# Will this change to a Trainium2 kernel pass its check?

The kernel runs 3 model parts in a row (commandr, nemotron, minicpmd) on the 8 cores of one Trainium2 chip. It is written with Tile and Bass and kept as a source tree under src/, which a build step joins into one file. The check builds it, runs it in the instruction-level simulator with the race detector on, and compares the outputs with a reference. The source before the change passes.

## The change

~~~diff
--- a/src/commandr/plan.py
+++ b/src/commandr/plan.py
@@ -49,8 +49,6 @@
         + [(f"c.{part}.wide", TT * P * 2, "start", "c.qkv") for part in ("cos", "sin")],
     ),
     **pack(LOW + 69, [("c.ynat", TT * OWN * P * 2, "c.sum", "c.write")]),
-    **pack(LOW + 12, [("c.all0", CORES * OWN * P * 2, "c.write", "n.hand")]),
-    **pack(LOW + 22, [("c.all1", CORES * OWN * P * 2, "c.write", "n.hand")]),
-    **pack(LOW, [("c.all2", CORES * OWN * P * 2, "c.write", "n.hand")]),
+    **pack(LOW, [("c.all", TT * CORES * OWN * P * 2, "c.write", "n.hand")]),
 }
 
--- a/src/commandr/write.py
+++ b/src/commandr/write.py
@@ -1,5 +1,5 @@
-from src.commandr.config import OWN, TT
-from src.common import transpose
+from src.commandr.config import D, OWN, TT
+from src.common import root, transpose
 from src.common.hw import BF, CORES, P
 def flips(k, b, banks):
     b.ynat = k.arena.get("c.ynat", [P, TT, OWN, P], BF)
@@ -11,9 +11,13 @@
             box.append(transpose.blocks(k, "yflip", banks[tt % len(banks)], src, P))
         jobs.append((0.4, start, lambda tt=tt, box=box: k.nc.scalar.copy(out=b.ynat[:, tt, :, :], in_=box[0][:])))
     return jobs
-def pairs(k, b):
-    b.full = [k.arena.get(f"c.all{tt}", [P, OWN, CORES, P], BF) for tt in range(TT)]
-    return [(b.full[tt][:, j, :, :], b.ynat[:, tt, j, :]) for tt in range(TT) for j in range(OWN)]
-def save(k, b, out, tt):
-    k.nc.sync.dma_start(out=out[tt * P : (tt + 1) * P, :], in_=b.full[tt][:].rearrange("p j r d -> p (j r d)"), cond=k.root)
+def send(k, b):
+    b.full = k.arena.get("c.all", [P, CORES, TT * OWN * P], BF)
+    root.send(k, b.full[:], b.ynat[:].rearrange("p t j d -> p (t j d)"))
+def save(k, b, out):
+    src = b.full[:].rearrange("p r (t j d) -> p r t j d", t=TT, d=P)
+    for tt in range(TT):
+        for j in range(OWN):
+            dst = out[tt * P : (tt + 1) * P, j * D // OWN : (j + 1) * D // OWN].rearrange("p (r d) -> p r d", d=P)
+            k.nc.sync.dma_start(out=dst, in_=src[:, :, tt, j, :], cond=k.root)
 
--- a/src/common/plan.py
+++ b/src/common/plan.py
@@ -1,5 +1,5 @@
 from src.common.hw import KB, P
-CONST, LOW, RING, TOP = 0, 12, 84, 207
+CONST, LOW, RING, TOP = 0, 12, 87, 207
 def pack(base, rows):
     out, at = {}, int(base * KB)
     for name, size, first, last in rows:
--- a/src/common/root.py
+++ b/src/common/root.py
@@ -12,20 +12,18 @@
 def engines(arm, sender):
     first = arm.logical - arm.logical % CORES
     return get_dma_mask_from_physical(physical(first + sender, arm.node_id_4), physical(first, arm.node_id_4))
-def send(k, pairs):
+def send(k, dst, src):
     tc = k.tc
-    outs = [dst for dst, _ in pairs]
-    with tc.collective(replica_groups=GROUP, shared_outs=outs, sems=1, stream="root", alternate_barrier_sems=True) as cc:
+    with tc.collective(replica_groups=GROUP, shared_outs=[dst], sems=1, stream="root", alternate_barrier_sems=True) as cc:
         (recv,) = cc.sems
         for arm in tc.SwitchCoreId([mybir.EngineType.Pool], n=SLOTS * TRN2_NUM_CORES_PER_NODE):
             rank = arm.logical % CORES
             target = PhysicalAddress.from_phys(physical(arm.logical - rank, arm.node_id_4))
-            for dst, src in pairs:
-                cc.remote_dma(
-                    dst[:, rank, :], src, remote_sem=recv, pid=target.pnc, routing_id=target.rid,
-                    dma_engine_mask=engines(arm, rank),
-                )
+            cc.remote_dma(
+                dst[:, rank, :], src, remote_sem=recv, pid=target.pnc, routing_id=target.rid,
+                dma_engine_mask=engines(arm, rank),
+            )
             if rank == 0:
                 total = sum(bin(engines(arm, r)).count("1") for r in range(CORES))
-                cc.wait_inc(recv, total * len(pairs), acquire=outs)
+                cc.wait_inc(recv, total, acquire=[dst])
 
--- a/src/nemotron/plan.py
+++ b/src/nemotron/plan.py
@@ -55,10 +55,10 @@
             ("n.next", OWN * NEXT * 2, "n.up", "n.hand"),
         ],
     ),
-    **pack(LOW + 9, [("n.own1", ROWS * 4, "n.attn", "n.sum")]),
+    **pack(LOW + 72, [("n.own1", ROWS * 4, "n.attn", "n.sum")]),
     **pack(LOW + 43.25, [("n.send", ROWS * 2, "n.attn", "n.norm2")]),
     **pack(LOW, [("n.recvB", KT * LATE * 2, "n.sum", "n.sum")]),
     **pack(LOW + 20, [("n.ynat", TT * OWN * P * 2, "n.sum", "n.write")]),
-    **pack(LOW + 8, [(f"n.out{t}", CORES * OWN * P * 2, "n.write", "n.write") for t in range(TT)]),
+    **pack(LOW + 8, [("n.out", TT * CORES * OWN * P * 2, "n.write", "n.write")]),
 }
 
--- a/src/nemotron/write.py
+++ b/src/nemotron/write.py
@@ -1,4 +1,4 @@
-from src.common import handover, transpose
+from src.common import handover, root, transpose
 from src.common.exchange import Round
 from src.common.hw import ALU, BF, CORES, P
 from src.nemotron.config import LATE, NEXT, OWN, TOKENS, TT
@@ -18,11 +18,14 @@
         rows = min(P, TOKENS - t * P)
         ps = transpose.blocks(k, "nflip", bank, [b.yT[:, j, t * P : t * P + rows] for j in range(OWN)], rows)
         k.nc.scalar.copy(out=b.ynat[0:rows, t, :, :], in_=ps[:])
-def pairs(k, b):
-    b.full = [k.arena.get(f"n.out{t}", [P, OWN, CORES, P], BF) for t in range(TT)]
-    return [(b.full[t][:, j, :, :], b.ynat[:, t, j, :]) for t in range(TT) for j in range(OWN)]
-def save(k, b, out, t):
-    rows = min(P, TOKENS - t * P)
-    src = b.full[t][0:rows, :, :, :].rearrange("p j r d -> p (j r d)")
-    k.nc.sync.dma_start(out=out[t * P : t * P + rows, :], in_=src, cond=k.root)
+def send(k, b):
+    b.full = k.arena.get("n.out", [P, CORES, TT * OWN * P], BF)
+    root.send(k, b.full[:], b.ynat[:].rearrange("p t j d -> p (t j d)"))
+def save(k, b, out):
+    src = b.full[:].rearrange("p r (t j d) -> p r t j d", t=TT, d=P)
+    for t in range(TT):
+        rows = min(P, TOKENS - t * P)
+        for j in range(OWN):
+            dst = out[t * P : t * P + rows, j * CORES * P : (j + 1) * CORES * P].rearrange("p (r d) -> p r d", d=P)
+            k.nc.sync.dma_start(out=dst, in_=src[0:rows, :, t, j, :], cond=k.root)
 
--- a/src/schedule.py
+++ b/src/schedule.py
@@ -4,9 +4,8 @@
 from src.commandr import loads as c_loads
 from src.commandr import write as c_write
 from src.commandr.config import OWN as C_OWN
-from src.commandr.config import TT
 from src.commandr.plan import BUFFERS as COMMANDR
-from src.common import norms, root, rope
+from src.common import norms, rope
 from src.common.arena import Arena
 from src.common.consts import Consts
 from src.common.filler import Filler
@@ -25,7 +24,6 @@
 from src.nemotron import mlp as n_mlp
 from src.nemotron import write as n_write
 from src.nemotron.config import EPS, NEXT, OWN, TOKENS
-from src.nemotron.config import TT as N_TT
 from src.nemotron.plan import BUFFERS as NEMOTRON
 def setup(tc, ins, outs, stack):
     k = SimpleNamespace(tc=tc, nc=tc.nc, ins=ins, outs=outs)
@@ -81,10 +79,9 @@
             commandr.add_up(k, c, 3, (6,))
             filler.add(c_write.flips(k, c, (5,)))
             filler.drain()
-            root.send(k, c_write.pairs(k, c))
+            c_write.send(k, c)
         def save():
-            for tt in range(TT):
-                c_write.save(k, c, outs[0], tt)
+            c_write.save(k, c, outs[0])
             minicpmd.prepare(k, m)
             filler.add(queries.absorb_weights(k, m, 6))
             filler.add(n_mlp.down_rest(k, n, (6, 7)))
@@ -106,10 +103,5 @@
         def turn_rest():
             n_write.add(k, n, (6, 7))
             n_write.flip(k, n, 6)
-        def to_root():
-            root.send(k, n_write.pairs(k, n))
-        def saves():
-            for t in range(N_TT):
-                n_write.save(k, n, outs[1], t)
-        minicpmd.finish(k, m, (turn_rest, to_root, saves))
+        minicpmd.finish(k, m, (turn_rest, lambda: n_write.send(k, n), lambda: n_write.save(k, n, outs[1])))
 
~~~

## Review

The diff joins the c.all tiles in one at LOW and the n.out tiles in one at the unchanged LOW+8, moves n.own1 in the arena and raises RING from 84 to 87. This first look, taken from the hunk in src/commandr/plan.py, is to find which buffers lie near LOW and RING on the commandr side and over which stages they live.

~~~text
$ cat -n src/commandr/plan.py | sed -n '1,60p'
1	from src.commandr.config import FT, HEADS, KT, OWN, TOKENS, TT
2	from src.common.hw import CORES, P
3	from src.common.plan import CONST, LOW, pack
4	BUFFERS = {
5	    **pack(
6	        CONST + 2,
7	        [
8	            ("c.columns", KT * 4, "start", "end"),
9	            ("c.cos", TOKENS * 2, "start", "end"),
10	            ("c.sin", TOKENS * 2, "start", "end"),
11	            ("c.stats", 1024, "start", "c.qkv"),
12	        ],
13	    ),
14	    **pack(LOW, [("c.hT", KT * TOKENS * 2, "start", "c.ffn")]),
15	    **pack(LOW, [(f"c.{name}{i}", CORES * TOKENS * 2, "c.out0", "c.sum") for i in range(2) for name in ("part", "recv")]),
16	    **pack(
17	        LOW + 24,
18	        [
19	            ("c.qraw", HEADS * TOKENS * 2, "start", "c.attn"),
20	            ("c.kraw", TOKENS * 2, "start", "c.attn"),
21	            ("c.qT", HEADS * TOKENS * 2, "start", "c.attn"),
22	            ("c.kT", TOKENS * 2, "start", "c.attn"),
23	            ("c.v", TT * P * 2, "start", "c.attn"),
24	            ("c.p0", TOKENS * 2, "start", "c.attn"),
25	            ("c.p1", TOKENS * 2, "start", "c.attn"),
26	            ("c.pT0", TT * TOKENS * 2, "start", "c.attn"),
27	            ("c.pT1", TT * TOKENS * 2, "start", "c.attn"),
28	            ("c.soft", 96, "start", "c.attn"),
29	            ("c.rtmp", HEADS * P * 4, "start", "c.attn"),
30	            ("c.ktmp", P * 4, "start", "c.attn"),
31	            ("c.gate0", TOKENS * 4, "start", "c.ffn"),
32	            ("c.gate1", TOKENS * 4, "start", "c.ffn"),
33	        ],
34	    ),
35	    **pack(
36	        LOW + 45,
37	        [
38	            ("c.mixT", HEADS * TOKENS * 2, "start", "c.out1"),
39	            ("c.hidT", FT * TOKENS * 2, "start", "c.out1"),
40	            ("c.xcol", TT * OWN * P * 2, "start", "c.ffn"),
41	            ("c.xT", OWN * TOKENS * 2, "start", "c.sum"),
42	        ],
43	    ),
44	    **pack(LOW + 59.25, [("c.yT", OWN * TOKENS * 2, "c.out0", "c.write")]),
45	    **pack(
46	        LOW + 59.25,
47	        [("c.rows", P * 2, "start", "c.qkv")]
48	        + [(f"c.{part}.table", TT * 64 * 2, "start", "c.qkv") for part in ("cos", "sin")]
49	        + [(f"c.{part}.wide", TT * P * 2, "start", "c.qkv") for part in ("cos", "sin")],
50	    ),
51	    **pack(LOW + 69, [("c.ynat", TT * OWN * P * 2, "c.sum", "c.write")]),
52	    **pack(LOW + 12, [("c.all0", CORES * OWN * P * 2, "c.write", "n.hand")]),
53	    **pack(LOW + 22, [("c.all1", CORES * OWN * P * 2, "c.write", "n.hand")]),
54	    **pack(LOW, [("c.all2", CORES * OWN * P * 2, "c.write", "n.hand")]),
55	}
~~~

That look showed c.ynat at LOW+69 from c.sum to c.write, c.part and c.recv from LOW until c.sum, and the three old c.all tiles. The diff also moves n.own1 to LOW+72 and joins the n.out tiles at LOW+8, so which nemotron buffers and stage ranges surround those places?

~~~text
$ cat -n src/nemotron/plan.py | sed -n '1,66p'
1	from src.common.hw import CORES, P
2	from src.common.plan import CONST, LOW, pack
3	from src.nemotron.config import HEADS, KT, LATE, NEXT, OWN, TOKENS, TT, UT
4	ROWS = OWN * TOKENS
5	WIDE = KT * TOKENS * 2
6	BUFFERS = {
7	    **pack(CONST + 6.5, [("n.columns", 4 * KT * 4, "start", "end"), ("n.cos", TOKENS * 2, "start", "end"), ("n.sin", TOKENS * 2, "start", "end")]),
8	    **pack(
9	        LOW + 65,
10	        [("n.rows", P * 2, "start", "c.ffn")]
11	        + [(f"n.{part}.table", TT * 32 * 2, "start", "c.ffn") for part in ("cos", "sin")]
12	        + [(f"n.{part}.wide", TT * P * 2, "start", "c.ffn") for part in ("cos", "sin")],
13	    ),
14	    **pack(LOW + 24, [("n.x0", WIDE, "c.out0", "n.norm1")]),
15	    **pack(
16	        LOW + 24,
17	        [
18	            ("n.qraw", HEADS * TOKENS * 2, "c.out1", "n.attn"),
19	            ("n.kraw", TOKENS * 2, "c.out1", "n.attn"),
20	            ("n.qT", HEADS * TOKENS * 2, "c.out1", "n.attn"),
21	            ("n.kT", TOKENS * 2, "c.out1", "n.attn"),
22	            ("n.v", TT * P * 2, "c.out1", "n.attn"),
23	            ("n.pA", HEADS * P * 2, "c.out1", "n.attn"),
24	            ("n.pB", HEADS * TOKENS * 2, "c.out1", "n.attn"),
25	            ("n.pTA", HEADS * TOKENS * 2, "c.out1", "n.attn"),
26	            ("n.pTB", HEADS * 64 * 2, "c.out1", "n.attn"),
27	            ("n.vraw", TOKENS * 2, "c.out1", "n.attn"),
28	            ("n.soft", 64, "c.out1", "n.attn"),
29	            ("n.rtmp", 2 * TOKENS * 4, "c.out1", "n.attn"),
30	        ],
31	    ),
32	    **pack(LOW, [("n.x1", WIDE, "n.qkv", "n.norm2")]),
33	    **pack(LOW + 33, [("n.h", WIDE, "n.norm1", "n.qkv")]),
34	    **pack(LOW + 33, [("n.h2", WIDE, "n.norm2", "n.up")]),
35	    **pack(LOW + 33, [("n.partB", KT * LATE * 2, "n.down", "n.sum")]),
36	    **pack(LOW + 42, [("n.mixT", HEADS * TOKENS * 2, "n.norm1", "n.proj")]),
37	    **pack(LOW + 33, [("n.mixed", WIDE, "n.attn", "n.proj")]),
38	    **pack(
39	        LOW + 62.25,
40	        [
41	            ("n.sq", OWN * TOKENS * 4, "c.out0", "n.norm2"),
42	            ("n.mine", 2 * TOKENS * 4, "c.out0", "n.norm2"),
43	            ("n.all", 2 * TOKENS * 4, "c.out0", "n.norm2"),
44	            ("n.mean", TOKENS * 4, "c.out0", "n.norm2"),
45	            ("n.rstd", TOKENS * 4, "c.out0", "n.norm2"),
46	        ],
47	    ),
48	    **pack(
49	        LOW + 45,
50	        [
51	            ("n.hid", UT * TOKENS * 2, "n.up", "n.down"),
52	            ("n.partA", KT * NEXT * 2, "n.up", "n.hand"),
53	            ("n.recvA", KT * NEXT * 2, "n.up", "n.hand"),
54	            ("n.yT", ROWS * 2, "n.up", "m.mix"),
55	            ("n.next", OWN * NEXT * 2, "n.up", "n.hand"),
56	        ],
57	    ),
58	    **pack(LOW + 9, [("n.own1", ROWS * 4, "n.attn", "n.sum")]),
59	    **pack(LOW + 43.25, [("n.send", ROWS * 2, "n.attn", "n.norm2")]),
60	    **pack(LOW, [("n.recvB", KT * LATE * 2, "n.sum", "n.sum")]),
61	    **pack(LOW + 20, [("n.ynat", TT * OWN * P * 2, "n.sum", "n.write")]),
62	    **pack(LOW + 8, [(f"n.out{t}", CORES * OWN * P * 2, "n.write", "n.write") for t in range(TT)]),
63	}
~~~

The nemotron plan showed n.x1 at LOW from n.qkv to n.norm2, n.h at LOW+33, and an own1 that used to sit at LOW+9. What are the numeric sizes behind OWN, TOKENS, KT, TT, NEXT and LATE?

~~~text
$ grep -rnE '^(OWN|TOKENS|KT|TT|CORES|NEXT|LATE|HEADS|UT|FT|D|KB|P|CONST|EPS)\b.*=|^[A-Z, ]+ = |RING|TOP' src
src/nemotron/config.py:3:TOKENS = 192
src/nemotron/config.py:4:TT = 2
src/nemotron/config.py:5:D = 3072
src/nemotron/config.py:6:KT = D // P
src/nemotron/config.py:7:OWN = KT // CORES
src/nemotron/config.py:8:HEADS = 3
src/nemotron/config.py:9:UP = 9216 // CORES
src/nemotron/config.py:10:UT = UP // P
src/nemotron/config.py:11:EPS = 1e-5
src/nemotron/config.py:12:NEXT = 32
src/nemotron/config.py:13:LATE = TOKENS - NEXT
src/nemotron/config.py:14:ATTENTION = SimpleNamespace(HEADS=HEADS, TOKENS=TOKENS, SCALE=0.088388348)
src/nemotron/config.py:15:ORDER = [j * CORES + core for core in range(CORES) for j in range(OWN)]
src/nemotron/layer.py:8:GROUPS = [slice(i, i + 3) for i in range(0, KT, 3)]
src/nemotron/plan.py:4:ROWS = OWN * TOKENS
src/nemotron/plan.py:5:WIDE = KT * TOKENS * 2
src/nemotron/plan.py:6:BUFFERS = {
src/nemotron/attention.py:3:LAST = TOKENS - P
src/nemotron/qkv.py:4:HALF = KT // 2
src/commandr/norm.py:4:STEP = transpose.BLOCKS
src/commandr/config.py:3:NAME = "commandr"
src/commandr/config.py:4:TOKENS = 384
src/commandr/config.py:5:TT = TOKENS // P
src/commandr/config.py:6:D = 4096
src/commandr/config.py:7:KT = D // P
src/commandr/config.py:8:HEADS = 4
src/commandr/config.py:9:E = 128
src/commandr/config.py:10:FF = 7168 // CORES
src/commandr/config.py:11:FT = FF // P
src/commandr/config.py:12:NEXT = 192
src/commandr/config.py:13:OWN = 4
src/commandr/config.py:15:COLS = 512
src/commandr/config.py:16:EPS = 1e-5
src/commandr/config.py:17:SCALE = 0.088388348
src/commandr/config.py:18:ATTENTION = SimpleNamespace(HEADS=HEADS, TOKENS=TOKENS, SCALE=SCALE)
src/commandr/plan.py:4:BUFFERS = {
src/commandr/ffn.py:3:CHUNK = 16
src/common/stages.py:1:ORDER = (
src/common/stages.py:28:INDEX = {name: i for i, name in enumerate(ORDER)}
src/common/transpose.py:2:BLOCKS = 8
(96 lines in all)
~~~

The same plan rows carry a first and a last stage. How does the arena named in src/schedule.py of the diff use those stages, and which file holds the check on overlap?

~~~text
$ cat -n src/common/arena.py | sed -n '1,60p'
1	from src.common.hw import BANK, KB, width
2	from src.common.stages import INDEX
3	SBUF_BYTES = 207 * KB
4	BANKS = 8
5	def check(plan):
6	    rows = sorted(plan.items(), key=lambda row: row[1][0])
7	    for i, (name, (at, size, first, last)) in enumerate(rows):
8	        assert at % 32 == 0 and 0 <= at and at + size <= SBUF_BYTES, (name, at, size)
9	        assert INDEX[first] <= INDEX[last], name
10	        for other, (at2, _, first2, last2) in rows[i + 1 :]:
11	            if at2 >= at + size:
12	                break
13	            apart = INDEX[last] < INDEX[first2] or INDEX[last2] < INDEX[first]
14	            assert apart, f"{name} and {other} share bytes while both live"
15	class Arena:
16	    def __init__(self, tc, stack, plan):
17	        check(plan)
18	        self.plan = plan
19	        self.taken = set()
20	        self.sbuf = stack.enter_context(tc.sbuf_pool(name="arena", bufs=1))
21	        self.psum = stack.enter_context(tc.psum_pool(name="banks", bufs=1))
22	        self.count = 0
23	    def unique(self, name):
24	        self.count += 1
25	        return f"{name.replace('.', '_')}_{self.count}"
26	    def get(self, name, shape, dtype, part=0):
27	        at, size, _, _ = self.plan[name]
28	        need = width(dtype)
29	        for n in shape[1:]:
30	            need *= n
31	        assert part + need <= size, (name, shape, part + need, size)
32	        return self.at(name, shape, dtype, at + part)
33	    def at(self, name, shape, dtype, offset):
34	        label = self.unique(name)
35	        return self.sbuf.tile(list(shape), dtype, name=label, tag=label, offset=offset)
36	    def bank(self, name, shape, dtype, bank):
37	        need = width(dtype)
38	        for n in shape[1:]:
39	            need *= n
40	        assert bank * BANK + need <= BANKS * BANK, (name, bank, need)
41	        label = self.unique(name)
42	        return self.psum.tile(list(shape), dtype, name=label, tag=label, offset=bank * BANK)
~~~

The function check in arena.py asserts on any shared bytes between plan entries whose stage ranges meet (arena.py lines 5 to 14), and sizes are TT 3 and OWN 4 for commandr, TT 2 and 192 tokens for nemotron. In what order do the stages named in the plans run?

~~~text
$ cat -n src/common/stages.py | sed -n '1,28p'
1	ORDER = (
2	    "start",
3	    "c.qkv",
4	    "c.attn",
5	    "c.ffn",
6	    "c.out0",
7	    "n.norm1",
8	    "c.out1",
9	    "c.sum",
10	    "n.qkv",
11	    "n.attn",
12	    "n.proj",
13	    "n.norm2",
14	    "c.write",
15	    "n.up",
16	    "n.down",
17	    "n.hand",
18	    "m.cache",
19	    "m.q",
20	    "n.sum",
21	    "m.attn",
22	    "m.mix",
23	    "n.write",
24	    "m.ffn",
25	    "m.final",
26	    "end",
27	)
28	INDEX = {name: i for i, name in enumerate(ORDER)}
~~~

RING moves from 84 to 87, and the constants grep gave no line for its use within its first 40. Which code sits around the one-shot sender in root.py, and how are the semaphore and the DMA mask set there?

~~~text
$ cat -n src/common/root.py | sed -n '1,40p'
1	from concourse import mybir
2	from concourse.libnrt import (
3	    TRN2_NUM_CORES_PER_NODE,
4	    PhysicalAddress,
5	    get_dma_mask_from_physical,
6	    logical_to_physical_core_id,
7	)
8	from src.common.hw import CORES, GROUP
9	SLOTS = 4
10	def physical(logical, slot):
11	    return logical_to_physical_core_id(logical, slot, trn_type="TRN2")
12	def engines(arm, sender):
13	    first = arm.logical - arm.logical % CORES
14	    return get_dma_mask_from_physical(physical(first + sender, arm.node_id_4), physical(first, arm.node_id_4))
15	def send(k, pairs):
16	    tc = k.tc
17	    outs = [dst for dst, _ in pairs]
18	    with tc.collective(replica_groups=GROUP, shared_outs=outs, sems=1, stream="root", alternate_barrier_sems=True) as cc:
19	        (recv,) = cc.sems
20	        for arm in tc.SwitchCoreId([mybir.EngineType.Pool], n=SLOTS * TRN2_NUM_CORES_PER_NODE):
21	            rank = arm.logical % CORES
22	            target = PhysicalAddress.from_phys(physical(arm.logical - rank, arm.node_id_4))
23	            for dst, src in pairs:
24	                cc.remote_dma(
25	                    dst[:, rank, :], src, remote_sem=recv, pid=target.pnc, routing_id=target.rid,
26	                    dma_engine_mask=engines(arm, rank),
27	                )
28	            if rank == 0:
29	                total = sum(bin(engines(arm, r)).count("1") for r in range(CORES))
30	                cc.wait_inc(recv, total * len(pairs), acquire=outs)
~~~

The diff's hunk in src/schedule.py sends, saves and hands on in a chain. Which statements run between the commandr send, its save, and the nemotron send?

~~~text
$ cat -n src/schedule.py | sed -n '28,107p'
28	from src.nemotron.config import TT as N_TT
29	from src.nemotron.plan import BUFFERS as NEMOTRON
30	def setup(tc, ins, outs, stack):
31	    k = SimpleNamespace(tc=tc, nc=tc.nc, ins=ins, outs=outs)
32	    k.arena = Arena(tc, stack, {**SHARED, **COMMANDR, **NEMOTRON, **MINICPMD})
33	    at, size, _, _ = k.arena.plan["ring"]
34	    k.stream = Stream(k, at, size)
35	    stack.enter_context(tc.manual_schedule())
36	    k.consts = Consts(k, (EPS, M_EPS))
37	    return k
38	def run(tc, ins, outs):
39	    with ExitStack() as stack:
40	        k = setup(tc, ins, outs, stack)
41	        filler = Filler()
42	        fill = filler.fill
43	        norms.tables(k)
44	        head = c_loads.start(k)
45	        c = commandr.start(k, head[:2])
46	        k.stream.push(head[2:])
47	        n, m = nemotron.constants(k), minicpmd.constants(k)
48	        c.angles.widen()
49	        k.consts.more()
50	        k.consts.crot = k.consts.selection("crot", P, rope.interleaved)
51	        k.stream.push(c_loads.ffn(k) + sum((c_loads.out(k, j) for j in range(C_OWN)), []))
52	        k.sync_pid = k.nc.sync.partition_id()
53	        k.root = k.sync_pid < 1
54	        k.stream.push(n_loads.qkv(k) + n_loads.proj(k) + n_loads.up(k) + n_loads.down(k))
55	        caches = [m_loads.cache(k, s) for s in range(SEQ)]
56	        k.stream.push(m_loads.queries(k) + caches[0] + caches[1] + m_loads.mix(k) + caches[2] + caches[3] + m_loads.ffn(k))
57	        k.pid = k.nc.gpsimd.partition_id()
58	        n.angles.widen()
59	        k.consts.nrot = k.consts.selection("nrot", P, rope.halves(32))
60	        m.turn = turn.make(k, m.tables)
61	        commandr.project(k, c)
62	        def constants():
63	            nemotron.turn_constants(k, n, 5)
64	            minicpmd.turn_constants(k, m, 4)
65	        commandr.feed(k, c, constants)
66	        norms.tables(k)
67	        n.x0 = k.arena.get("n.x0", [P, OWN, CORES, TOKENS], BF)
68	        norm = nemotron.column_norm(k, 0)
69	        commandr.hand_over(k, c, n.x0, norm, filler)
70	        n.own0 = c.yT
71	        nemotron.normalize(k, n, n.x0[:].rearrange("p j r t -> p (j r) t"), norm, "a", 1, fill)
72	        norm = nemotron.column_norm(k, 5)
73	        recv, part = commandr.last_buffers(c)
74	        r = nemotron.attend(k, n, fill, lambda: nemotron.open_middle(k, n, norm, recv))
75	        filler.drain()
76	        nemotron.middle(k, n, r, norm, fill)
77	        r.scatter(recv, part)
78	        r.close()
79	        nemotron.normalize(k, n, n.x1[:].rearrange("p r (j t) -> p (r j) t", t=TOKENS), norm, "m", 3, fill)
80	        def last():
81	            commandr.add_up(k, c, 3, (6,))
82	            filler.add(c_write.flips(k, c, (5,)))
83	            filler.drain()
84	            root.send(k, c_write.pairs(k, c))
85	        def save():
86	            for tt in range(TT):
87	                c_write.save(k, c, outs[0], tt)
88	            minicpmd.prepare(k, m)
89	            filler.add(queries.absorb_weights(k, m, 6))
90	            filler.add(n_mlp.down_rest(k, n, (6, 7)))
91	        landing = k.arena.get("m.xin", [P, CORES, OWN * NEXT], BF)
92	        nemotron.feed(k, n, last)
93	        r = nemotron.open_hand_over(k, n, landing[:])
94	        m.x = k.arena.get("m.x", [P, OWN, CORES, NEXT], BF)
95	        nemotron.hand_over(k, n, r, m.x, landing[:], save, fill)
96	        fill(6)
97	        def turn_cache(s):
98	            if s == 0:
99	                filler.drain()
100	                n_write.scatter(k, n)
101	            if s < SEQ:
102	                for job in cache.flips(k, s, (6, 7)):
103	                    job[1]()
104	                    job[2]()
105	        minicpmd.attend(k, m, turn_cache)
106	        def turn_rest():
107	            n_write.add(k, n, (6, 7))
~~~

On the printed stage order c.write stands after n.norm2, so plan entries are apart by that check, yet schedule.py lines 73, 77 and 81 scatter into buffers of commandr.last_buffers and add up shard 3 just before the send. Where do last_buffers, arena.at and each direct offset, RING and own1 stand?

~~~text
$ grep -rnE 'last_buffers|arena\.at\(|arena\.plan|RING|own1|"c\.(part|recv)|c\.\{name|c\.(part|recv)|offset|n\.own|"m\.xin|"m\.x"' src
src/nemotron/layer.py:61:    b.own1 = get("n.own1", [P, OWN, TOKENS], F32)
src/nemotron/layer.py:68:        k.nc.vector.tensor_tensor(out=b.own1[:, j, :], in0=ps[:], in1=b.own0[:, j, 0:TOKENS], op=ALU.add)
src/nemotron/layer.py:69:        k.nc.scalar.copy(out=send[:, j, :], in_=b.own1[:, j, :])
src/nemotron/layer.py:94:    k.nc.vector.tensor_tensor(out=b.next[:], in0=ps[:].rearrange("p (j t) -> p j t", t=NEXT), in1=b.own1[:, :, 0:NEXT], op=ALU.add)
src/nemotron/plan.py:58:    **pack(LOW + 9, [("n.own1", ROWS * 4, "n.attn", "n.sum")]),
src/nemotron/write.py:13:        k.nc.vector.tensor_tensor(out=b.yT[:, j, late], in0=ps[:], in1=b.own1[:, j, late], op=ALU.add)
src/schedule.py:33:    at, size, _, _ = k.arena.plan["ring"]
src/schedule.py:52:        k.sync_pid = k.nc.sync.partition_id()
src/schedule.py:70:        n.own0 = c.yT
src/schedule.py:73:        recv, part = commandr.last_buffers(c)
src/schedule.py:91:        landing = k.arena.get("m.xin", [P, CORES, OWN * NEXT], BF)
src/schedule.py:94:        m.x = k.arena.get("m.x", [P, OWN, CORES, NEXT], BF)
src/commandr/layer.py:89:def last_buffers(b):
src/commandr/plan.py:15:    **pack(LOW, [(f"c.{name}{i}", CORES * TOKENS * 2, "c.out0", "c.sum") for i in range(2) for name in ("part", "recv")]),
src/commandr/buffers.py:24:    b.part = [get(f"c.part{i}", [P, CORES, TOKENS], BF) for i in range(2)]
src/commandr/buffers.py:25:    b.recv = [get(f"c.recv{i}", [P, CORES, TOKENS], BF) for i in range(2)]
src/common/arena.py:33:    def at(self, name, shape, dtype, offset):
src/common/arena.py:35:        return self.sbuf.tile(list(shape), dtype, name=label, tag=label, offset=offset)
src/common/arena.py:42:        return self.psum.tile(list(shape), dtype, name=label, tag=label, offset=bank * BANK)
src/common/stream.py:62:            tile = self.k.arena.at(load.name, load.shape, BF, self.base + at)
src/common/plan.py:2:CONST, LOW, RING, TOP = 0, 12, 84, 207
src/common/plan.py:15:SHARED["ring"] = (RING * KB, (TOP - RING) * KB, "start", "end")
src/minicpmd/plan.py:15:    **pack(LOW + 65.625, [("m.x", CORES * 96 * 2, "n.up", "m.mix"), ("m.recv", CORES * SLOT * 2, "n.up", "m.attn")]),
src/minicpmd/plan.py:29:    **pack(LOW + 60.5, [("m.xin", CORES * 96 * 2, "n.down", "m.q")]),
src/build.py:89:            self.edits.append((n.lineno, n.col_offset, n.end_col_offset, new))
src/build.py:95:                self.edit(n.lineno, n.col_offset, n.id, new)
src/build.py:103:                        self.edits.append((a.lineno, a.col_offset, a.end_col_offset, f"{a.name} as {self.prefix}{short}"))
src/build.py:105:                        self.edits.append((a.lineno, a.col_offset, a.end_col_offset, f"{a.name}, {short} as {self.prefix}{short}"))
src/build.py:108:            self.edits.append((n.lineno, n.col_offset, n.end_col_offset, "global " + ", ".join(self.prefix + x for x in n.names)))
src/build.py:112:            self.edit(n.lineno, line.index(n.name.encode(), line.index(b"class " if isinstance(n, ast.ClassDef) else b"def ", n.col_offset) + 4), n.name, self.prefix + n.name)
~~~

m.x and m.recv are packed from LOW+65.625 and live from n.up, m.x to m.mix and m.recv to m.attn, near the new n.own1 at LOW+72, and m.xin sits at LOW+60.5. How far do the minicpmd entries reach, and over which stages?

~~~text
$ cat -n src/minicpmd/plan.py | sed -n '1,60p'
1	from src.common.hw import CORES, P
2	from src.common.plan import CONST, LOW, pack
3	from src.minicpmd.config import B, D, FT, HC, HEADS, KT, LAT, LT, OK, OT, SEQ, SLOT, ST
4	BUFFERS = {
5	    **pack(
6	        CONST + 9.5,
7	        [
8	            ("m.columns", (2 * KT + LT) * 4, "start", "end"),
9	            ("m.rows", P * 2, "start", "end"),
10	            ("m.turn", P * 2, "start", "end"),
11	            ("m.same", P * 2, "start", "end"),
12	            ("m.angle", 4 * 32, "start", "end"),
13	        ],
14	    ),
15	    **pack(LOW + 65.625, [("m.x", CORES * 96 * 2, "n.up", "m.mix"), ("m.recv", CORES * SLOT * 2, "n.up", "m.attn")]),
16	    **pack(
17	        LOW + 53.25,
18	        [
19	            ("m.sq", KT * B * 2, "n.down", "m.q"),
20	            ("m.h", KT * B * 2, "n.down", "m.q"),
21	            ("m.rstd", B * 4, "n.down", "m.q"),
22	            ("m.qsb", HC * B * 2, "n.down", "m.q"),
23	            ("m.kraw", B * 2, "n.down", "m.q"),
24	            ("m.ln", LT * B * 4, "n.down", "m.q"),
25	            ("m.ukT", LT * HC * P * 2, "n.down", "m.q"),
26	            ("m.send", CORES * SLOT * 2, "n.down", "m.q"),
27	        ],
28	    ),
29	    **pack(LOW + 60.5, [("m.xin", CORES * 96 * 2, "n.down", "m.q")]),
30	    **pack(LOW + 53.25, [("m.pT", SEQ * ST * HEADS * 2, "m.attn", "m.attn")]),
31	    **pack(
32	        LOW + 42,
33	        [
34	            ("m.pnew", SEQ * HEADS * 2, "n.down", "m.attn"),
35	            ("m.top", SEQ * HEADS * 2, "n.down", "m.attn"),
36	            ("m.max", SEQ * 4, "n.down", "m.attn"),
37	            ("m.dg", SEQ * HEADS * 2, "n.down", "m.attn"),
38	            ("m.rinv", 2 * HEADS * 4, "n.down", "m.attn"),
39	            ("m.ctx", LT * HEADS * SEQ * 2, "n.down", "m.mix"),
40	        ],
41	    ),
42	    **pack(LOW + 62.25, [("m.qrot", 4 * SEQ * HEADS * 2, "n.down", "m.attn"), ("m.latrow", SEQ * LAT * 2, "n.down", "m.attn")]),
43	    **pack(
44	        LOW + 52.5,
45	        [
46	            ("m.send2", CORES * OK * SEQ * 2, "m.mix", "m.mix"),
47	            ("m.recv2", CORES * OK * SEQ * 2, "m.mix", "m.mix"),
48	            ("m.send3", OT * B * 2, "m.mix", "m.mix"),
49	            ("m.recv3", CORES * OT * B * 2, "m.mix", "m.mix"),
50	            ("m.x4", KT * B * 4, "m.mix", "m.final"),
51	            ("m.sq4", KT * B * 2, "m.mix", "m.ffn"),
52	            ("m.h4", KT * B * 2, "m.mix", "m.ffn"),
53	            ("m.rstd4", B * 4, "m.mix", "m.ffn"),
54	            ("m.gate", FT * B * 4, "m.mix", "m.ffn"),
55	            ("m.hid", FT * B * 2, "m.mix", "m.ffn"),
56	        ],
57	    ),
58	    **pack(LOW + 42, [("m.send4", KT * B * 2, "m.ffn", "m.final"), ("m.recv4", KT * B * 2, "m.ffn", "m.final"), ("m.mine", KT * B * 2 // CORES, "m.ffn", "m.final"), ("m.sums", KT * B * 2, "m.ffn", "m.final"), ("m.y", KT * B * 2, "m.ffn", "m.final"), ("m.ynat", D * 2, "m.ffn", "m.final")]),
59	}
~~~

The grep for last_buffers pointed to commandr/layer.py line 89, where last_buffers is defined, while add_up for shard 3 runs in last() before the send. Which of the part and recv tiles does it hand to the scatter, and what does add_up read?

~~~text
$ cat -n src/commandr/layer.py | sed -n '44,116p'
44	    next(chunks)
45	    for _ in attention.steps(k, b):
46	        next(chunks)
47	    b.xT = k.arena.get("c.xT", [P, OWN, TOKENS], BF)
48	    residual.flip(k, b.xcol, b.xT, 4)
49	    between()
50	    for _ in chunks:
51	        pass
52	    buffers.make_out(k, b)
53	def add_up(k, b, j, banks):
54	    ps = handover.fold(k, banks[j % len(banks)], b.recv[j % 2], [b.xT[:, j, :]])
55	    k.nc.scalar.copy(out=b.yT[:, j, :], in_=ps[:])
56	def hand_over(k, b, x_next, norm, filler):
57	    pieces = [out.piece(k, b, j, (1, 2, 3)) for j in range(NEXT_OWN)]
58	    filler.add(out.piece(k, b, NEXT_OWN, (4, 5)))
59	    def finish(j, r):
60	        add_up(k, b, j, (6, 7))
61	        own = b.yT[:, j, 0:NEXT]
62	        wait = r.gather(x_next[:, j, :, :], own, held=j == 0)
63	        norm.add(own)
64	        return wait
65	    def run(jobs):
66	        for _, begin, end in jobs:
67	            begin()
68	            end()
69	    mine, everyone = norm.rows_buffers()
70	    scatter = lambda j: r.scatter(b.recv[j % 2][:], b.part[j % 2][:])
71	    with Round(k, [t[:] for t in b.recv] + [x_next[:], everyone], 7) as r:
72	        run(pieces[0])
73	        scatter(0)
74	        run(pieces[1])
75	        scatter(1)
76	        added = finish(0, r)
77	        run(pieces[2][:4])
78	        k.stream.hold()
79	        run(pieces[2][4:])
80	        added()
81	        scatter(2)
82	        finish(1, r)
83	        filler.fill(4)
84	        finish(2, r)
85	        norm.rows()
86	        r.gather_rows(everyone, mine)
87	        filler.fill(4)
88	    k.stream.release(everyone.bitcast(BF)[0:1, 0:16])
89	def last_buffers(b):
90	    i = NEXT_OWN % 2
91	    return b.recv[i][:], b.part[i][:]
~~~

recv1 and part1 at LOW+12 to LOW+24 are the last buffers if NEXT_OWN is 3, likely; the minicpmd entries placed relative to LOW all start at LOW+42 or higher, and the others are packed from CONST+9.5. The previous grep placed the ring's tiles at stream.py line 62. Can a ring of 120 KB instead of 123 KB make a load wait on something behind it?

~~~text
$ cat -n src/common/stream.py | sed -n '1,80p'
1	from src.common.hw import BF, P, width
2	class Load:
3	    def __init__(self, name, shape, source=None, store=None, clear=None):
4	        self.name, self.shape, self.source = name, shape, source
5	        self.store = store
6	        self.clear = clear
7	    @property
8	    def bytes(self):
9	        n = width(BF)
10	        for s in self.shape[1:]:
11	            n *= s
12	        return n
13	LANES = 4
14	SMALL = 8
15	DESCRIPTOR = 512
16	def cap(out):
17	    dims = [n for n in out.shape[1:] if n > 1]
18	    return {"max_dma_last_dim": DESCRIPTOR} if len(dims) == 1 and dims[0] * width(BF) % DESCRIPTOR == 0 else {}
19	class Stream:
20	    def __init__(self, k, base, size):
21	        self.k, self.base, self.size = k, base, size
22	        self.head = 0
23	        self.queue = []
24	        self.live = {}
25	        self.sems = [k.tc.alloc_semaphore(f"load{i}") for i in range(LANES)]
26	        self.small = [k.tc.alloc_semaphore(f"small{i}") for i in range(SMALL)]
27	        self.held = False
28	        self.gate = k.arena.get("k.gate", [1, 16], BF)
29	    def start(self, tile, out, source, sems=None):
30	        sems = sems or self.small
31	        sem = sems.pop(0)
32	        sems.append(sem)
33	        with self.k.tc.tile_critical(name="load", done={(sem, 16): [tile[:]]}):
34	            self.k.nc.sync.dma_start(out=out, in_=source, **cap(out)).then_inc(sem, 16)
35	    def push(self, loads):
36	        self.queue += loads
37	        self.pump()
38	    def free(self, *names):
39	        for name in names:
40	            del self.live[name]
41	        self.pump()
42	    def hold(self):
43	        self.held = True
44	    def release(self, arrival):
45	        self.held = False
46	        self.k.nc.sync.dma_start(out=self.gate[:], in_=arrival)
47	        self.pump()
48	    def room(self, nbytes):
49	        at = self.head if self.head + nbytes <= self.size else 0
50	        if any(at < end and first < at + nbytes for first, end, _ in self.live.values()):
51	            return None
52	        return at
53	    def pump(self):
54	        while self.queue and not self.held:
55	            load = self.queue[0]
56	            nbytes = -(-load.bytes // 32) * 32
57	            at = self.room(nbytes)
58	            if at is None:
59	                return
60	            self.queue.pop(0)
61	            self.head = at + nbytes
62	            tile = self.k.arena.at(load.name, load.shape, BF, self.base + at)
63	            self.live[load.name] = (at, at + nbytes, tile)
64	            if load.clear:
65	                self.k.nc.gpsimd.memset(load.clear(tile), 0.0)
66	            if load.source is not None:
67	                self.start(tile, load.store(tile) if load.store else tile[:], load.source, self.sems)
68	    def __getitem__(self, name):
69	        assert name in self.live, f"{name} is not loaded; the ring holds {sorted(self.live)}"
70	        return self.live[name][2]
71	def rows_by_partition(ap, first, last):
72	    return ap.rearrange("(p k) m -> p k m", p=P)[:, first:last, :]
73	def rows_by_tile(ap, first, last):
74	    return ap[first * P : last * P, :].rearrange("(k p) m -> p k m", p=P)
~~~

stream.py line 50 keeps a load off the bytes of live loads, a load without room stays queued, and line 69 asserts when a name that is not live is looked up, so a 120 KB ring stays open as the load sizes were not printed. From the root.py hunk: how does the library count increments and bound sizes for one remote_dma of 3072 bytes per partition?

~~~text
$ grep -rnE 'def remote_dma|dma_engine_mask.*(count|bit|len)|bit_count\(\)|count\("1"\)|assert.*(remote|dma_engine|elem_size|descriptor|num_elem)|max_dma_last_dim *[:=]' lib/concourse
(library or docs, not printed)
~~~

The grep showed library code in custom_comms that counts increments by the bits of the engine mask, but not the body of remote_dma or a size bound. Still open are load sizes against the smaller ring, the dependencies inside nemotron.feed, and the rows of n.ynat beyond 192 tokens. Does the check on the changed kernel pass?

## Verdict

1. The change merges each root send into one remote DMA per core, saves per tile and column group, joins c.all0 to c.all2 in one tile, and moves n.own1 and the ring.
2. Placement: c.all takes 3*8*4*128*2 bytes, 24 KB at LOW, from c.write to n.hand. n.x1 ends at n.norm2 and c.part/c.recv at c.sum, both earlier in stages.py; n.ynat and n.recvB start at n.sum, later. The old n.own1 at LOW+9 would have collided; it now takes LOW+72 to LOW+74.25. c.ynat ends at LOW+72, the ring starts at LOW+75. Old entries meeting the always-live ring had to end by LOW+72, so arena.check accepts this.
3. Late use: add_up(3) reads recv[1] at schedule.py line 81, before the send at line 84, so program order is kept. That the collective's entry barrier covers peers' writes is likely, not read.
4. Count: the sum over eight masks was multiplied by the pairs; one DMA per core now matches the plain sum. The body of remote_dma was not read.
5. Layout: column j*1024+r*128+d is kept in both outputs; nemotron's last tile saves 64 rows.
6. Open: the ring falls from 123 to 120 KB. stream.py lines 48 to 69 delay loads or assert, and load sizes were not read. This weighs most; it likely costs only time. n.ynat now also reuses bytes of c.all, likely ordered by the tile's release. Outcome: passes.

Forecast: passes.

## The check

~~~text
tile_stack_commandr_nemotron_minicpmd.py: 51 modules, 1969 lines
Relative error of output 0 in the simulator: 4.578e-03
Relative error of output 1 in the simulator: 8.292e-03
Relative error of output 2 in the simulator: 8.822e-03
1 passed
~~~

## What the pass rests on

The check passed, with the three relative errors below 9e-03, so none of the open hazards fired. The printed plans show that c.all now spans LOW to LOW+24 through n.hand, while n.own1 lives from n.attn to n.sum. What does the check say if n.own1 stays at its former place, LOW+9?

The move of n.own1 to LOW+72 guards the residual sums, which nemotron/layer.py line 94 and nemotron/write.py line 13 read after the commandr send, from the 24 KB tile c.all at LOW. Back at LOW+9, its 2304 bytes end at LOW+11.25, inside c.all, and the stage ranges n.attn to n.sum and c.write to n.hand meet. arena.py line 14 should then raise in the build, before any core runs.

~~~diff
--- a/src/nemotron/plan.py
+++ b/src/nemotron/plan.py
@@ -55,7 +55,7 @@
             ("n.next", OWN * NEXT * 2, "n.up", "n.hand"),
         ],
     ),
-    **pack(LOW + 72, [("n.own1", ROWS * 4, "n.attn", "n.sum")]),
+    **pack(LOW + 9, [("n.own1", ROWS * 4, "n.attn", "n.sum")]),
     **pack(LOW + 43.25, [("n.send", ROWS * 2, "n.attn", "n.norm2")]),
     **pack(LOW, [("n.recvB", KT * LATE * 2, "n.sum", "n.sum")]),
     **pack(LOW + 20, [("n.ynat", TT * OWN * P * 2, "n.sum", "n.write")]),
~~~

Likely refused: the build should stop in Arena's check with an AssertionError saying that c.all and n.own1 share bytes while both live; no simulator run should take place.

~~~text
tile_stack_commandr_nemotron_minicpmd.py: 51 modules, 1969 lines
src/main.py:5: in tile_stack_commandr_nemotron_minicpmd_kernel
src/schedule.py:38: in schedule__run
src/schedule.py:30: in schedule__setup
src/common/arena.py:17: in __init__
src/common/arena.py:14: in common_arena__check
E   AssertionError: c.all and n.own1 share bytes while both live
1 failed
~~~

## Why

The joined tile c.all takes 24 KB from LOW and is planned from c.write to n.hand. In src/nemotron/plan.py the change moves n.own1, planned from n.attn to n.sum, from LOW+9 to LOW+72, between the end of c.ynat and the ring, which now starts at LOW+75. With only n.own1 put back at LOW+9, the build stopped at src/common/arena.py line 14: "c.all and n.own1 share bytes while both live". The passing run does not isolate the single remote DMA per core with its smaller wait count, the new saves or the 120 KB ring. In these runs, a plan in which c.all and n.own1 shared bytes over meeting stage ranges was refused at the build, and plans that kept the commandr output tiles and n.own1 on separate bytes passed.

Read before the verdict: src/commandr/plan.py:1-60, src/nemotron/plan.py:1-66, src/common/arena.py:1-60, src/common/stages.py:1-28, src/common/root.py:1-40, src/schedule.py:28-107, src/minicpmd/plan.py:1-60, src/commandr/layer.py:44-116, src/common/stream.py:1-80.
